# Will this change to a Trainium2 kernel pass its check?

The kernel runs 3 model parts in a row (gemma1b, dsv2, olmo1) on the 8 cores of one Trainium2 chip. It is written with Tile and Bass and kept as a source tree under src/, which a build step joins into one file. The check builds it, runs it in the instruction-level simulator with the race detector on, and compares the outputs with a reference. The source before the change passes.

## The change

~~~diff
--- a/src/olmo1/config.py
+++ b/src/olmo1/config.py
@@ -1,4 +1,4 @@
 BATCH, D, PAIRS = 48, 2048, 96
 SCALE = 0.088388348
-CHUNK = 16
+CHUNK, PLACES = 16, 4
 
--- a/src/olmo1/inputs.py
+++ b/src/olmo1/inputs.py
@@ -1,8 +1,8 @@
 from src.common.stream import tiles
-from src.olmo1.config import CHUNK
+from src.olmo1.config import CHUNK, PLACES
 def load_keys(k, chunk, after):
     h, b = divmod(CHUNK * chunk, 48)
-    k.m["keys", chunk] = k.stream.load(k.sb["o_keys"][:, chunk % 2], k.ins["olmo1_k_past"][b : b + CHUNK, h, :, :].rearrange("b s e -> s b e"), after)
+    k.m["keys", chunk] = k.stream.load(k.sb["o_keys"][:, chunk % PLACES], k.ins["olmo1_k_past"][b : b + CHUNK, h, :, :].rearrange("b s e -> s b e"), after)
 def load_projection(k, i, k0, k1, after):
     out, name = k.sb["o_w"][:, k0:k1, 256 * i : 256 * i + 256], "qkv"[i]
     k.m.setdefault(("o_w", i), []).append(k.stream.load(out, tiles(k.ins[f"olmo1_w_{name}"], k0, k1), after))
--- a/src/olmo1/keys.py
+++ b/src/olmo1/keys.py
@@ -1,10 +1,10 @@
 from src.common.ops import act_copy, copy, turn
-from src.olmo1.config import CHUNK
+from src.olmo1.config import CHUNK, PLACES
 def turn_half(k, chunk, part, bank, on_act):
     sb = k.sb
     k.pe.wait(k.m["keys", chunk], k.banks.free[bank])
     for i in range(8):
-        t = turn(k, k.banks.turn(bank, 128, 128, 128 * i), sb["o_keys"][:, chunk % 2, 8 * part + i, :], k.c["ident"], mark=i == 7)
+        t = turn(k, k.banks.turn(bank, 128, 128, 128 * i), sb["o_keys"][:, chunk % PLACES, 8 * part + i, :], k.c["ident"], mark=i == 7)
     k.m["keys read", chunk] = t
     pair = CHUNK * chunk + 8 * part
     out, src = sb["o_kT"][:, pair : pair + 8, :].rearrange("p a s -> p (a s)"), k.banks.turn(bank, 128, 1024)
--- a/src/olmo1/plan.py
+++ b/src/olmo1/plan.py
@@ -3,7 +3,7 @@
     row = k.sb.row
     row("B", 0, ("o_kT", [128, 96, 128], BF), ("o_w", [128, 16, 768], BF))
     row("B", 24576 + 8192, ("y2_all", [48, 8, 256], BF))
-    row("C", 0, ("o_keys", [128, 2, 16, 128], BF))
+    row("C", 0, ("o_keys", [128, 4, 16, 128], BF))
     at = row("C", 0, ("o_v0", [128, 64, 128], BF), ("y1T", [128, 8, 2, 48], BF), ("o_c", [128, 16, 48], BF), ("o_sq", [128, 16, 48], BF),
              ("o_mix", [128, 8, 2, 48], BF))
     assert at <= 22656
--- a/src/schedule.py
+++ b/src/schedule.py
@@ -91,9 +91,7 @@
     d_inputs.load_tiles(k, "w_lift", 0, 4)
     d_inputs.load_tiles(k, "w_o", 0, 16)
     d_inputs.pad(k, done)
-    for name, tiles in (("gate", (0, 4, 8, 12)), ("up", (0, 4))):
-        for k0 in tiles:
-            d_inputs.load_up(k, name, k0, k0 + 4, done)
+    d_inputs.load_up(k, "gate", 0, 4, done)
 UP = ((0, 2), (1, 3))
 def gemma1b_down(k, g, banks=(0, 1, 2)):
     for c in range(3):
@@ -113,13 +111,12 @@
     act_tables.use(k, "exp")
     gemma1b_down(k, 1, (7, 4, 5))
     fold.fold_lift(k)
-    late(0), late(1)
+    late(0), late(1), late(2)
     finish.start(k, 0, 7)
-    late(2)
+    late(3)
     finish.end(k, 0, 4)
-    late(3)
+    late(4)
     finish.send(k, 0, 5)
-    late(4)
     finish.start(k, 1, 6)
     late(5)
     finish.end(k, 1, 7)
@@ -144,8 +141,12 @@
 def turn_keys(k, banks, *halves):
     for n in halves:
         o_keys.turn_half(k, n // 2, n % 2, banks[n % 2], n % 2 == 1)
-        if n % 2 and n // 2 < 4:
-            o_inputs.load_keys(k, n // 2 + 2, k.m["keys read", n // 2])
+def stream_for_mlp(k):
+    for name, first in (("gate", 4), ("up", 0)):
+        for k0 in range(first, 16, 4):
+            d_inputs.load_up(k, name, k0, k0 + 4, k.m["yr", 0])
+    d_inputs.load_down(k, k.m["folded"])
+    k.m["kT free"] = k.m["up done", 2]
 def dsv2_attention(k):
     project.latents(k, 0, 4)
     project.rotate_keys(k, 0, 3)
@@ -156,15 +157,13 @@
     project.rotate_keys(k, 1, 3)
     queries(k, 1, (5, 6, 7))
     finish.rows(k, 1, (0, 1))
-    for k0 in (8, 12):
-        d_inputs.load_up(k, "up", k0, k0 + 4, k.m["kvT", 1])
-    d_inputs.load_down(k, k.m["folded"])
-    k.m["kT free"] = k.m["up done", 2]
     lift_half(k, 0, (4, 5, 2, 3))
     d_attend.scores(k, 0, 0, 6)
     d_attend.scores(k, 0, 1, 7)
     d_attend.softmax(k, 0, (6, 7))
     lift_half(k, 1, (4, 5, 0, 1))
+    for chunk, free in ((0, k.m["query", 1, 1]), (1, k.m["query", 1, 1]), (2, [k.m["kn", 1, 1], k.m["d_v", 1]])):
+        o_inputs.load_keys(k, chunk, free)
     d_attend.turn_probs(k, 0, 0, 2)
     d_attend.turn_probs(k, 0, 1, 3)
     d_attend.mix(k, 0, 0, 6)
@@ -172,6 +171,7 @@
     d_attend.scores(k, 1, 0, 4)
     d_attend.scores(k, 1, 1, 5)
     d_attend.softmax(k, 1, (4, 5))
+    turn_keys(k, (0, 1), 0)
     finish.start(k, 2, 0)
     finish.end(k, 2, 1)
     d_attend.turn_probs(k, 1, 0, 2)
@@ -179,27 +179,26 @@
     d_attend.mix(k, 1, 0, 6)
     d_attend.mix(k, 1, 1, 7)
     finish.rows(k, 2, (0, 1))
-    for c in (0, 1):
-        o_inputs.load_keys(k, c, [k.m["query", 1, 1], k.m["down", 2]])
-    warm(k, 6, 2)
+    turn_keys(k, (2, 3), 1, 2, 3)
     d_out.w_o(k, 0, 4)
     d_out.residual(k, 0, 4)
-    turn_keys(k, (6, 7), 0)
+    turn_keys(k, (6, 7), 4)
     d_out.send(k, 0, 0)
     d_out.w_o(k, 1, 5)
+    for chunk in (3, 4, 5):
+        o_inputs.load_keys(k, chunk, k.m["d_out", 1] if chunk == 3 else k.m["keys read", chunk - 4])
     d_out.residual(k, 1, 5)
-    turn_keys(k, (6, 7), 1)
+    turn_keys(k, (6, 7), 5)
     d_out.send(k, 1, 1)
-    turn_keys(k, (6, 7), 2, 3)
+    turn_keys(k, (6, 7), 6, 7)
     o_project.prepare(k)
     d_mlp.zero_rows(k)
 def stream_for_olmo1(k):
     for i in range(3):
         for k0 in (0, 8):
-            o_inputs.load_projection(k, i, k0, k0 + 8, k.m["xg", 0] if i + k0 == 0 else ())
-    free = [k.m["d_out", 1], k.m["xg", 1]]
+            o_inputs.load_projection(k, i, k0, k0 + 8, ())
     for part in (2, 3, 4):
-        o_inputs.load_values(k, part, free)
+        o_inputs.load_values(k, part, k.m["keys read", part] if part < 4 else ())
 def dsv2_mlp_and_olmo1(k):
     up = lambda g, j: d_mlp.up_tile(k, g, j, UP[j % 2])
     def down(g, *quads, banks=(0, 1, 2, 3)):
@@ -212,14 +211,16 @@
     d_mlp.act(k, 0)
     up(1, 0)
     down(0, 0, 1, 2, 3, banks=(4, 5, 6, 7))
-    turn_keys(k, (4, 5), 4, 5)
+    turn_keys(k, (4, 5), 8, 9)
     up(1, 1)
-    turn_keys(k, (4, 5), 6, 7)
+    turn_keys(k, (4, 5), 10, 11)
     up(1, 2)
     d_mlp.finish(k, 0, 6)
     o_project.send(k)
     up(1, 3)
-    turn_keys(k, (4, 5), 8, 9)
+    for part in (0, 1):
+        o_inputs.load_values(k, part, k.m["keys read", part + 4])
+    o_inputs.load_wo(k, k.m["y1b", 0])
     up(1, 4)
     up(1, 5)
     d_mlp.act(k, 1)
@@ -232,14 +233,9 @@
         o_project.project(k, i, 5)
     o_project.token_scales(k, 4)
     down(1, 2, 3)
-    turn_keys(k, (6, 7), 10)
+    o_inputs.load_values(k, 5, k.m["d_y", 1].read)
     o_project.rotate(k, 4, 5)
-    turn_keys(k, (6, 7), 11)
     up(2, 1)
-    for part in (0, 1):
-        o_inputs.load_values(k, part, k.m["keys read", 5])
-    o_inputs.load_wo(k, k.m["y1b", 0])
-    o_inputs.load_values(k, 5, k.m["d_y", 1].read)
     o_attend.scores(k, 0, 96, 4)
     up(2, 2)
     o_attend.turn_scores(k, 4, 5, 6)
@@ -266,6 +262,7 @@
     gemma1b_out(k)
     stream_for_dsv2(k)
     gemma1b_mlp(k)
+    stream_for_mlp(k)
     dsv2_attention(k)
     stream_for_olmo1(k)
     dsv2_mlp_and_olmo1(k)
~~~

## Review

The change widens o_keys from two to four places in row C, moves key, value and weight loads, and edits schedule.py. Which files does src/ hold?

~~~text
$ wc -l src/*
    1 src/NAME
  206 src/build.py
    3 src/common/act_tables.py
   37 src/common/arena.py
   10 src/common/banks.py
   71 src/common/consts.py
   28 src/common/exchange.py
   17 src/common/finished.py
   34 src/common/kit.py
   29 src/common/lanes.py
   23 src/common/norms.py
   28 src/common/ops.py
   23 src/common/softmax.py
   16 src/common/stream.py
    7 src/common/warm.py
   32 src/dsv2/attend.py
    9 src/dsv2/config.py
   42 src/dsv2/fold.py
   31 src/dsv2/inputs.py
   37 src/dsv2/lift.py
   56 src/dsv2/mlp.py
   47 src/dsv2/out.py
   29 src/dsv2/plan.py
   53 src/dsv2/project.py
    9 src/dsv2/rows.py
   39 src/gemma1b/attend.py
    9 src/gemma1b/config.py
   38 src/gemma1b/finish.py
   48 src/gemma1b/inputs.py
   61 src/gemma1b/mlp.py
   43 src/gemma1b/out.py
   28 src/gemma1b/plan.py
   57 src/gemma1b/qkv.py
   18 src/gemma1b/tables.py
   45 src/gemma1b/turn_x.py
   32 src/main.py
   57 src/olmo1/attend.py
    3 src/olmo1/config.py
   14 src/olmo1/inputs.py
   14 src/olmo1/keys.py
   19 src/olmo1/out.py
   17 src/olmo1/plan.py
   46 src/olmo1/project.py
  275 src/schedule.py
 1741 total
~~~

The directory listing shows src/common/stream.py with 16 lines, which the changed loads use. Which queue and semaphore does a load take, and what does its third argument, the wait, do?

~~~text
$ cat -n src/common/stream.py | sed -n '1,16p'
1	from src.common.lanes import Mark
2	def tiles(dram, k0, k1, p=128):
3	    return dram[p * k0 : p * k1, :].rearrange("(k p) c -> p k c", p=p)
4	class Stream:
5	    def __init__(self, k, depth=16):
6	        self.k, self.depth, self.count = k, depth, 0
7	        self.ring = [k.tc.alloc_semaphore(f"stream{i}") for i in range(depth)]
8	    def load(self, out, in_, after=()):
9	        sp = self.k.sp
10	        sp.wait(after)
11	        turn, slot = divmod(self.count, self.depth)
12	        self.count += 1
13	        if turn:
14	            sp.wait(Mark(self.ring[slot], 16 * turn))
15	        sp.eng.dma_start(out=out, in_=in_).then_inc(self.ring[slot], 16)
16	        return Mark(self.ring[slot], 16 * (turn + 1))
~~~

The directory listing shows src/olmo1/plan.py with 17 lines, edited by the change. Where do o_keys, the o_v tiles, o_w and o_kT lie after the change, and what lies beside them?

~~~text
$ cat -n src/olmo1/plan.py | sed -n '1,17p'
1	from src.common.kit import BF, F32
2	def place(k):
3	    row = k.sb.row
4	    row("B", 0, ("o_kT", [128, 96, 128], BF), ("o_w", [128, 16, 768], BF))
5	    row("B", 24576 + 8192, ("y2_all", [48, 8, 256], BF))
6	    row("C", 0, ("o_keys", [128, 2, 16, 128], BF))
7	    at = row("C", 0, ("o_v0", [128, 64, 128], BF), ("y1T", [128, 8, 2, 48], BF), ("o_c", [128, 16, 48], BF), ("o_sq", [128, 16, 48], BF),
8	             ("o_mix", [128, 8, 2, 48], BF))
9	    assert at <= 22656
10	    row("D", 36864, ("o_v1", [128, 16, 128], BF))
11	    at = row("D", 46272, ("o_v2", [128, 16, 128], BF), ("o_wo", [128, 16, 256], BF))
12	    assert at == 58560
13	    at = row("D", 40960, ("o_e", [96, 128], F32), ("o_p", [96, 128], BF), ("o_pT", [128, 96], BF), ("o_qk", [128, 4, 48], BF),
14	             ("o_vT", [128, 96], F32), ("o_q", [128, 96], BF), ("o_qxk", [128, 96], F32))
15	    assert at <= 43712
16	    row("D", 25600, ("o_cg", [128, 16, 48], BF))
17	    row("D", 31232, ("o_s", [128, 96], F32))
~~~

The directory listing shows src/dsv2/plan.py with 29 lines, whose tiles live while the moved key loads now run. Which dsv2 tiles lie in row C and row B, at which offsets?

~~~text
$ cat -n src/dsv2/plan.py | sed -n '1,29p'
1	from src.common.kit import BF, F32
2	from src.dsv2.config import FF, GROUPS, PAD
3	def place(k):
4	    row = k.sb.row
5	    row("C", 0, ("d_wq", [128, 9, 384], BF), ("d_wkv", [128, 9, 192], BF), ("d_lift", [128, 4, 512], BF), ("d_wo", [128, 16, 256], BF),
6	        ("d_down", [128, 6, 2048], BF))
7	    row("C", 27264, ("d_wq_raw", [128, 16, 384], BF), ("d_wkv_raw", [128, 16, 192], BF))
8	    row("A", 0, ("d_gate", [128, 16 * FF + PAD], BF), ("d_up", [128, 16 * FF + PAD], BF))
9	    at = row("D", 43712, *((f"yr{h}", [128, 8, 11, 16], BF) for h in (0, 1)),
10	             *((f"kvT{h}", [128, 512], BF) for h in (0, 1)), *((f"kv_src{h}", [128, 64], BF) for h in (0, 1)),
11	             *((f"k_raw{h}", [128, 128], BF) for h in (0, 1)))
12	    at = row("D", at, ("qn", [128, 2, 256], BF), ("q_raw", [128, 256], BF), ("q_rot", [128, 256], BF), ("d_t1", [128, 128], F32),
13	        ("d_t2", [128, 128], F32), ("d_cosT", [128, 256], BF), ("d_sinT", [128, 256], BF), ("d_mix_src", [128, 2, 128], BF),
14	        ("k_rot", [128, 256], BF), ("kn", [128, 2, 256], BF), ("fold", [128, 384], F32))
15	    assert k.sb.at["fold"] == 58304 and at <= 60096
16	    row("D", 60096, ("x2", [128, 2, 256], F32))
17	    row("D", 0, ("lat_sq0", [128, 4, 128], BF), ("lat_r0", [128, 128], F32), ("d_prob0", [128, 2, 128], F32), ("d_probn0", [128, 2, 128], BF),
18	        ("d_probT0", [128, 2, 128], BF), ("d_v", [128, 2, 256], BF), ("d_mix0", [128, 8, 2, 128], BF))
19	    row("D", 8704, ("lat_sq1", [128, 4, 128], BF), ("lat_r1", [128, 128], F32), ("d_probn1", [128, 2, 256], BF), ("d_probT1", [128, 2, 256], BF))
20	    row("D", 13312, ("d_mix1", [128, 8, 2, 128], BF))
21	    row("D", 17408, ("xg1", [128, 8, 258], BF), ("d_prob1", [128, 2, 256], F32))
22	    row("D", 27136, ("xg0", [128, 8, 258], BF), ("xg_src", [128, 2, 258], BF))
23	    row("D", 12288, ("x2_sq", [128, 2, 256], BF))
24	    row("D", 0, ("r2", [128, 256], F32), ("d_a", [128, 6, 128], BF))
25	    row("D", 3584, ("y1_tok", [128, 2, 256], BF), *((f"d_hid{g}", [128, 6, n], BF) for g, (_, n) in enumerate(GROUPS)), ("y1b", [128, 2, 256], BF))
26	    row("D", 8704, *((f"d_y_src{g}", [128, 8, 2, n], BF) for g, (_, n) in enumerate(GROUPS)))
27	    for g, place_ in enumerate((58560, 43712, 32768)):
28	        row("D", place_, (f"d_y_dst{g}", [128, 8, 2, GROUPS[g][1]], BF))
29	    row("B", 24576, ("y1_all0", [128, 8, 256], BF), ("y1_all1", [128, 8, 256], BF))
~~~

The directory listing shows src/gemma1b/plan.py with 28 lines, whose tiles are live when stream_for_dsv2 loads. Which gemma1b tiles lie in the rows that the gate, up and key loads write?

~~~text
$ cat -n src/gemma1b/plan.py | sed -n '1,28p'
1	from src.common.kit import BF, F32
2	from src.gemma1b.config import EACH, FF, GROUPS, KT, OWN, PAD
3	BLOCK = 8704
4	def place(k):
5	    row = k.sb.row
6	    row("A", 0, ("x_tok", [128, 3, 1152], BF), ("xT", [128, 9, 384], BF), ("w_k", [128, 9, 256], BF), ("w_v", [128, 9, 256], BF),
7	        ("w_q", [128, 9, 256], BF), ("w_o", [128, 8, 1152], BF))
8	    row("B", 0, ("w_gate", [128, KT * FF + PAD], BF), ("w_up", [128, KT * FF + PAD], BF), ("w_down", [128, 7, 1152], BF))
9	    row("C", 22656, ("junk", [128, 3, 1152], BF), ("x48", [48, 1152], BF))
10	    at = row("D", 0, ("mask", [128, 2, 384], BF), ("cos", [128, 3, 128], BF), ("sin", [128, 3, 128], BF), ("head_gains", [1, 512], BF),
11	             ("ck", [128, 3, 256], F32), ("sk", [128, 3, 256], F32), ("cq", [128, 2, 256], F32), ("sq", [128, 2, 256], F32),
12	             ("kT", [128, 2, 384], BF), ("qT", [128, 2, 192], BF), ("v", [128, 3, 256], BF), ("t1", [128, 2, 256], F32),
13	             ("t2", [128, 2, 256], F32), ("kr", [128, 2, 256], BF), ("prob", [128, 2, 384], F32), ("probn", [128, 2, 384], BF),
14	             ("probT", [128, 3, 192], BF))
15	    at = row("D", at, ("mix_src", [128, 8, 2, 24], BF), ("mix", [128, 8, 2, 24], BF), ("cos_q", [128, 2, 128], BF), ("sin_q", [128, 2, 128], BF))
16	    assert at <= 32768
17	    at = row("D", 32768, ("xo", [128, KT, OWN], BF), ("x1", [128, KT, OWN], F32))
18	    for slot in (0, 1):
19	        at = row("D", at, (f"nsq{slot}", [128, KT, EACH], BF), (f"yg{slot}", [128, KT, EACH], F32), (f"x1g{slot}", [128, KT, EACH], F32))
20	    for g in range(GROUPS):
21	        at = row("D", at, (f"h_src{g}", [128, KT, EACH], BF), (f"yr_src{g}", [128, KT + 2, EACH], BF))
22	    at = row("D", at, ("y0_tok", [16, 1152], BF))
23	    assert at <= 43712
24	    for g in range(GROUPS):
25	        row("D", BLOCK * g, (f"hT{g}", [128, 8, KT, EACH], BF), (f"hid{g}", [128, 7, 128], BF), (f"y_src{g}", [128, 8, KT, EACH], BF),
26	            (f"y_dst{g}", [128, 8, KT, EACH], BF))
27	    row("D", BLOCK * 2 + 2304 + 1792, ("gate2", [128, 7, 128], BF))
28	    row("D", BLOCK * GROUPS, ("act1", [128, 2, 128], BF))
~~~

dsv2/plan.py places d_lift at 10368 to 14464 in row C, under o_keys places 2 and 3. Hazard: chunk 2 overwrites d_lift while lift.py still reads it. Which instructions set kn 1 1 and d_v 1, and which reads do they follow?

~~~text
$ cat -n src/dsv2/lift.py | sed -n '1,37p'
1	from src.common.kit import ACT, ALU, F32
2	from src.common.norms import column_sums
3	from src.common.ops import activate, mm, rsqrt, tt
4	def _latents(k, g, j):
5	    return k.sb[f"kvT{g}"][:, 128 * j : 128 * j + 128]
6	def latent_squares(k, g):
7	    k.m["lat_sq", g] = []
8	    for j in range(4):
9	        out, x = k.sb[f"lat_sq{g}"][:, j, :], _latents(k, g, j)
10	        lane = (k.act, k.dve)[j % 2]
11	        lane.wait(k.m["kvT", g])
12	        k.m["lat_sq", g].append(tt(lane, out, x, x, ALU.mult) if j % 2 else activate(k, out, x, ACT.Square))
13	def keys(k, g, h, bank):
14	    w = k.sb["d_lift"][:].rearrange("p k (h c) -> p k h c", h=2)
15	    k.pe.wait(k.m["kvT", g], k.m["d_lift"], k.banks.free[bank])
16	    for j in range(4):
17	        k.m["lifted", g, h] = mm(k, k.banks.acc(bank, 128, 128), w[:, j, h, 0:128], _latents(k, g, j), j == 0, j == 3, mark=j == 3)
18	def latent_scales(k, g, bank):
19	    sb, sq = k.sb, k.sb[f"lat_sq{g}"]
20	    rows, scale = sb.tiny(f"lat_rows{g}", [128, 1], F32), sb[f"lat_r{g}"]
21	    sums, _ = column_sums(k, bank, [sq[:, j, :] for j in range(4)], sb["over512"][:], [k.m["lat_sq", g], k.m["over512"]])
22	    for j in range(4):
23	        v = mm(k, k.banks.acc(bank, 128, 1, 128), sq[:, j, :], sb["over512"][:, 0:1], j == 0, j == 3, mark=j == 3)
24	    k.act.wait(v, k.m["eps"])
25	    k.m["lat_r", g] = rsqrt(k, scale[:], scale[:], sums, 1.0, sb["eps"][:])
26	    k.m["lat_rows", g] = k.banks.free[bank] = rsqrt(k, rows[:], rows[:], k.banks.acc(bank, 128, 1, 128), 1.0, sb["eps"][:])
27	def scale_keys(k, g, h, bank):
28	    k.dve.wait(k.m["lifted", g, h], k.m["lat_r", g])
29	    out = k.sb["kn"][:, h, 128 * g : 128 * g + 128]
30	    k.m["kn", g, h] = k.banks.free[bank] = tt(k.dve, out, k.banks.acc(bank, 128, 128), k.sb[f"lat_r{g}"][:], ALU.mult)
31	def values(k, g, bank):
32	    w = k.sb["d_lift"][:].rearrange("p k (h c) -> p k h c", h=2)
33	    k.pe.wait(k.m["kvT", g], k.m["d_lift"], k.banks.free[bank])
34	    for j in range(4):
35	        t = mm(k, k.banks.acc(bank, 128, 256), _latents(k, g, j), w[:, j, :, 128:256], j == 0, j == 3, mark=j == 3)
36	    k.act.wait(t, k.m["lat_rows", g])
37	    k.m["d_v", g] = k.banks.free[bank] = activate(k, k.sb["d_v"][:, g, :], k.banks.acc(bank, 128, 256), ACT.Copy, scale=k.sb[f"lat_rows{g}"][:])
~~~

dsv2/plan.py places d_wo at 14464 to 22656 in row C, under o_keys place 3, and o_v1 lost the wait on xg 1. Hazard: chunk 3 overwrites d_wo before w_o reads it. What does d_out 1 mark, and what sets xg?

~~~text
$ cat -n src/dsv2/out.py | sed -n '1,47p'
1	import concourse.bass as bass
2	from src.common.kit import ALU, F32, I32, X
3	from src.common.norms import over_tokens, squares
4	from src.common.ops import copy, mm, rsqrt, tt
5	from src.dsv2.config import YT
6	def _cols(g):
7	    return slice(128 * g, 128 * g + 128)
8	def w_o(k, g, bank):
9	    sb = k.sb
10	    k.pe.wait(k.m["d_mix", g], k.m["loaded", "d_wo"], k.banks.free[bank])
11	    for m in (0, 1):
12	        for j in range(16):
13	            k.m["d_out", g] = mm(k, k.banks.acc(bank, 128, 128, 128 * m), sb["d_wo"][:, j, 128 * m : 128 * m + 128],
14	                                 sb[f"d_mix{g}"][:, j // 2, j % 2, :], j == 0, j == 15, mark=j == 15)
15	def residual(k, g, bank):
16	    sb, dve = k.sb, k.dve
17	    shape = lambda a: a.rearrange("p (r o t) -> p r o t", r=8, o=1)
18	    dve.wait(k.m["d_out", g], k.m["gains"])
19	    for m in (0, 1):
20	        x = sb[f"yr{g}"][:, :, bass.ds((k.dve_pid * 2 + m) % YT, 1), :]
21	        a = tt(dve, shape(sb["x2"][:, m, _cols(g)]), shape(k.banks.acc(bank, 128, 128, 128 * m)), x, ALU.add)
22	    k.banks.free[bank] = k.m["x2", g] = a
23	    dve.wait(a)
24	    e = tt(dve, sb["xg_src"][:, g, 0:256].rearrange("p (m t) -> p m t", m=2), sb["x2"][:, :, _cols(g)], over_tokens(k.g["d_m"], 128), ALU.mult)
25	    k.m["xg_src", g] = e
26	    k.m["x2_sq", g] = squares(k, sb["x2"][:, :, _cols(g)], a, sb["x2_sq"][:, :, _cols(g)])
27	def send(k, g, bank):
28	    sb = k.sb
29	    k.pe.wait(k.m["x2_sq", g], k.m["ones"], k.banks.free[bank])
30	    for m in (0, 1):
31	        t = mm(k, k.banks.acc(bank, 128, 1), sb["x2_sq"][:, m, _cols(g)], sb["ones"][:, 0:1], m == 0, m == 1, mark=m == 1)
32	    k.dve.wait(t)
33	    a = k.banks.free[bank] = copy(k.dve, sb["xg_src"].bitcast(F32)[:, g, 128:129], k.banks.acc(bank, 128, 1))
34	    before = [k.m["y0b", 2], k.m["y0_rows", 2].read] if g else []
35	    k.m["xg", g] = k.exchange.gather(sb[f"xg{g}"].bitcast(I32)[:], sb["xg_src"].bitcast(I32)[:, g, :], "R p c -> S p R c", after=[a, k.m["xg_src", g], *before])
36	def token_scales(k, g, bank):
37	    sb = k.sb
38	    total, scale = sb.tiny(f"x2_total{g}", [128, 1], F32), sb.tiny(f"x2_scale{g}", [128, 1], F32)
39	    k.dve.wait(k.m["xg", g])
40	    parts = sb[f"xg{g}"].bitcast(F32)[:, :, 128:129].rearrange("p r c -> p c r")
41	    a = k.dve.done(k.nc.vector.tensor_reduce(out=total[:], in_=parts, axis=X, op=ALU.add))
42	    k.act.wait(a, k.m["eps"])
43	    a = rsqrt(k, scale[:], scale[:], total[:], 1.0 / 2048, sb["eps"][:])
44	    k.pe.wait(a, k.m["ident_f"], k.banks.free[bank])
45	    t = mm(k, k.banks.acc(bank, 128, 128), scale[:].to_broadcast([128, 128]), sb["ident_f"][:], True, True, mark=True)
46	    k.dve.wait(t)
47	    k.m["r2", g] = k.banks.free[bank] = copy(k.dve, sb["r2"][:, _cols(g)], k.banks.acc(bank, 128, 128))
~~~

The schedule moves finish.start, end and send of gemma1b group 0 against late tiles, and loads now wait on yr 0. Where does finish.py set yr?

~~~text
$ cat -n src/gemma1b/finish.py | sed -n '1,38p'
1	from src.common.kit import ALU, F32, I32
2	from src.common.norms import squares, token_scale
3	from src.common.ops import act_copy, tt, turn
4	from src.gemma1b.config import EACH, KT
5	from src.gemma1b.mlp import total
6	from src.gemma1b.out import norm_end, norm_start, own
7	def start(k, g, bank):
8	    y, ready = total(k, g, bank)
9	    k.banks.free[bank] = norm_start(k, g, y, ready, k.g["g_m2"])
10	def y0_of(k, g):
11	    return k.sb[f"yr_src{g}"][:, 0:9, :]
12	def end(k, g, bank):
13	    sb, y = k.sb, y0_of(k, g)
14	    a = norm_end(k, g, bank)
15	    k.dve.wait(a)
16	    k.m["y0b", g] = k.m["norm free", g % 2] = tt(k.dve, y, sb[f"yg{g % 2}"][:], sb["x1"][:, :, own(g)], ALU.add)
17	    if g < 2:
18	        k.m["y0 sq", g] = squares(k, y, k.m["y0b", g], sb[f"nsq{g % 2}"][:])
19	def send(k, g, bank):
20	    sb, src = k.sb, k.sb[f"yr_src{g}"]
21	    ones = [sb["twos"][:] if kt < 7 else sb["ones"][:] for kt in range(KT)]
22	    ready = [k.m["y0 sq", g], k.m["twos"]]
23	    scale = src.bitcast(F32)[:].rearrange("p a b -> p (a b)")[:, 72:88]
24	    a = k.m["norm free", g % 2] = token_scale(k, sb[f"nsq{g % 2}"][:], ready, scale, 2048, bank, ones)
25	    k.m["yr", g] = k.exchange.gather(sb[f"yr{g}"].bitcast(I32)[:].rearrange("p r a b -> p r (a b)"), src.bitcast(I32)[:].rearrange("p a b -> p (a b)"),
26	                                      "R p f -> S p R f", after=[a, k.m["y0b", g]])
27	def rows(k, g, banks):
28	    sb, done, before = k.sb, [], k.m.get("y0 read")
29	    k.pe.wait(k.m["y0b", g])
30	    for b, k0, k1 in ((banks[0], 0, 5), (banks[1], 5, 9)):
31	        k.pe.wait(k.banks.free[b])
32	        for kt in range(k0, k1):
33	            t = turn(k, k.banks.turn(b, EACH, 128, 128 * (kt - k0)), y0_of(k, g)[:, kt, :], k.c["ident"], mark=kt == k1 - 1)
34	        k.act.wait(t, before)
35	        e = k.banks.free[b] = act_copy(k, sb["y0_tok"][:, 128 * k0 : 128 * k1], k.banks.turn(b, EACH, 128 * (k1 - k0)))
36	        done.append(e)
37	    k.m["y0_rows", g] = k.exchange.gather(k.out_rows[g][:, :, :], sb["y0_tok"][:], "R p f -> S R p f", after=done)
38	    k.m["y0 read"] = k.m["y0_rows", g].read
~~~

stream.py waits in issue order on sp. The diff of inputs.py shows load_keys and load_projection but not load_values and load_wo. Which place does each value part take, and how do its marks combine?

~~~text
$ cat -n src/olmo1/inputs.py | sed -n '1,14p'
1	from src.common.stream import tiles
2	from src.olmo1.config import CHUNK
3	def load_keys(k, chunk, after):
4	    h, b = divmod(CHUNK * chunk, 48)
5	    k.m["keys", chunk] = k.stream.load(k.sb["o_keys"][:, chunk % 2], k.ins["olmo1_k_past"][b : b + CHUNK, h, :, :].rearrange("b s e -> s b e"), after)
6	def load_projection(k, i, k0, k1, after):
7	    out, name = k.sb["o_w"][:, k0:k1, 256 * i : 256 * i + 256], "qkv"[i]
8	    k.m.setdefault(("o_w", i), []).append(k.stream.load(out, tiles(k.ins[f"olmo1_w_{name}"], k0, k1), after))
9	def load_values(k, part, after):
10	    h, b = divmod(CHUNK * part, 48)
11	    out = k.sb["o_v0"][:, CHUNK * part : CHUNK * part + CHUNK, :] if part < 4 else k.sb[f"o_v{part - 3}"][:]
12	    k.m.setdefault("o_v", []).append(k.stream.load(out, k.ins["olmo1_v_past"][b : b + CHUNK, h, :, :].rearrange("b s e -> s b e"), after))
13	def load_wo(k, after):
14	    k.m["o_wo"] = k.stream.load(k.sb["o_wo"][:], tiles(k.ins["olmo1_w_o"], 0, 16), after)
~~~

The directory listing shows src/common/exchange.py with 28 lines; yr and d_y likely come from it. Which engine issues an exchange, how are semaphores counted, and what does a read mark mean?

~~~text
$ cat -n src/common/exchange.py | sed -n '1,28p'
1	from concourse import mybir
2	from src.common.lanes import Mark
3	F32 = mybir.dt.float32
4	class Exchange:
5	    def __init__(self, k):
6	        self.k, self.sends = k, 0
7	        self.all_read = []
8	    def _send(self, after, out, in_, **word):
9	        pool = self.k.pool
10	        pool.wait(after)
11	        n, self.sends = self.sends, self.sends + 1
12	        arrived, read = self.k.tc.alloc_semaphore(f"arrived{n}"), self.k.tc.alloc_semaphore(f"read{n}")
13	        trigger = pool.eng.remote_dma_broadcast_einops(out, in_, remote_sem=arrived, local_sem=read, **word)
14	        mark = Mark(arrived, trigger.ins.remote_sem_inc())
15	        mark.read = Mark(read, pool.eng.remote_dma_broadcast_local_sem_inc)
16	        mark.ready = after
17	        self.all_read.append(mark.read)
18	        return mark
19	    def prime(self):
20	        sb = self.k.sb
21	        if "prime_src" not in sb.tensors:
22	            self.k.m["prime_src"] = self.k.pool.done(self.k.nc.gpsimd.memset(sb.tiny("prime_src", [128, 2], F32)[:], 0.0))
23	        landing = sb.tiny(f"prime{self.sends}", [128, 8, 2], F32)
24	        self.all_read.append(self.gather(landing[:], sb["prime_src"][:], "R p c -> S p R c", after=[self.k.m["prime_src"]]))
25	    def gather(self, out, in_, word, after=()):
26	        return self._send(after, out, in_, repeat=word)
27	    def scatter(self, out, in_, word, after=()):
28	        return self._send(after, out, in_, rearrange=word)
~~~

The marks close chunks 2 and 3 against d_lift and d_wo. In out.py line 34, xg 1 waits for y0_rows 2 read, and o_v1 lost its wait on xg 1. How large are OWN, EACH and KT, so where does y0_tok lie?

~~~text
$ cat -n src/gemma1b/config.py | sed -n '1,9p'
1	TOKENS, D, HEAD, FF = 384, 1152, 256, 864
2	KT = 9
3	OWN = 48
4	EPS = 1e-6
5	SCALE = 0.0625
6	WINDOW = 256
7	HIDDEN = [(128 * j, min(128, FF - 128 * j)) for j in range(7)]
8	PAD = 128 * 7 - FF
9	GROUPS, EACH = 3, 16
~~~

exchange.py gives each send a read mark and an arrival mark. The load of o_v1 must follow the read of y0_tok by the last y0_rows send. Which lines of src/ wait for y0_rows, y0 read or any read mark, and on which engine?

~~~text
$ grep -rnE 'y0_rows|y0 read|y0_tok|\.read\b|all_read|\"xg\"' src
src/main.py:22:    k.out_rows = [nc.dram_tensor(f"y0_rows{g}", [8, 16, 1152], BF, addr_space="Shared") for g in range(3)]
src/gemma1b/plan.py:22:    at = row("D", at, ("y0_tok", [16, 1152], BF))
src/gemma1b/finish.py:28:    sb, done, before = k.sb, [], k.m.get("y0 read")
src/gemma1b/finish.py:35:        e = k.banks.free[b] = act_copy(k, sb["y0_tok"][:, 128 * k0 : 128 * k1], k.banks.turn(b, EACH, 128 * (k1 - k0)))
src/gemma1b/finish.py:37:    k.m["y0_rows", g] = k.exchange.gather(k.out_rows[g][:, :, :], sb["y0_tok"][:], "R p f -> S R p f", after=done)
src/gemma1b/finish.py:38:    k.m["y0 read"] = k.m["y0_rows", g].read
src/schedule.py:199:            o_inputs.load_projection(k, i, k0, k0 + 8, k.m["xg", 0] if i + k0 == 0 else ())
src/schedule.py:200:    free = [k.m["d_out", 1], k.m["xg", 1]]
src/schedule.py:242:    o_inputs.load_values(k, 5, k.m["d_y", 1].read)
src/schedule.py:260:    for name, arrival in (("y0_rows0", k.m["y0_rows", 0]), ("y0_rows1", k.m["y0_rows", 1]), ("y0_rows2", k.m["y0_rows", 2]), ("y1_all0", k.m["y1_rows", 0])):
src/schedule.py:274:    k.pool.wait(k.exchange.all_read)
src/common/exchange.py:7:        self.all_read = []
src/common/exchange.py:15:        mark.read = Mark(read, pool.eng.remote_dma_broadcast_local_sem_inc)
src/common/exchange.py:17:        self.all_read.append(mark.read)
src/common/exchange.py:24:        self.all_read.append(self.gather(landing[:], sb["prime_src"][:], "R p c -> S p R c", after=[self.k.m["prime_src"]]))
src/dsv2/mlp.py:6:    k.pe.wait(k.m["d_pad"], k.m[w], k.m["xg", h], k.banks.free[bank])
src/dsv2/attend.py:13:    k.act.wait(k.m["y", 2].read if g else None)
src/dsv2/attend.py:29:    k.act.wait(t, k.m["d_mix", 0].read if g else None)
src/dsv2/out.py:34:    before = [k.m["y0b", 2], k.m["y0_rows", 2].read] if g else []
src/dsv2/out.py:35:    k.m["xg", g] = k.exchange.gather(sb[f"xg{g}"].bitcast(I32)[:], sb["xg_src"].bitcast(I32)[:, g, :], "R p c -> S p R c", after=[a, k.m["xg_src", g], *before])
src/dsv2/out.py:39:    k.dve.wait(k.m["xg", g])
~~~

o_v1 and y0_tok share 800 bytes of row D in partitions 0 to 15, and the grep over src/ shows y0_rows 2 read waited only through pool. Does the check report this pair?

## Verdict

1. o_keys grows to four 4096-byte places. Chunk 2 waits for kn 1 1 and d_v 1, chunk 3 for d_out 1, so d_lift and d_wo are read. Chunks 4 and 5, and value parts 0 to 3, wait for keys read of their place. So these loads are closed.
2. Value part 4 is o_v1, row D 36864 to 40960. y0_tok starts at 32768 + 864 + 1728 + 2 x 1440 + 3 x 640 = 40160 and is 2304 bytes long: they share 40160 to 40960.
3. The y0_rows 2 send reads y0_tok (finish.py line 37). Before, o_v1 waited for xg 1, whose send waits for y0_rows 2 read (out.py lines 34 and 35).
4. Now part 4 is given an empty wait (its ring slot aside). Ahead of it on sp are, among others, d_out 1 and keys read 0 to 3, all PE marks; in the lines read none of them follows y0_rows 2 read. On this core the load may overwrite y0_tok while the send still reads it. This weighs most: a data race. How the detector treats a send's source was not read.

Forecast: data race.

## The check

~~~text
tile_stack_gemma1b_dsv2_olmo1.py: 42 modules, 1575 lines
E   concourse.bass_interp.WorkerRaceCondition: Worker process crashed during simulation: 2 (exit code 1), 3 (exit code 1), 6 (exit code 1), 7 (exit code 1), 8 (exit code 1)
E   Worker 2 raised bass_rust.RaceCondition: Single-core race (core 1)
E   WRITE(timed_kernel/o_v1_225) without proper synchronization with prior op READ(timed_kernel/y0_tok_140) that updates read16 to 16, but this WRITE only waited on read16 >= 0. The prior op reads the source of core 1's remote-DMA group 16: 7 of 8 directions arrived; core 1 semaphore 160: arrival value 4, this WRITE is ordered after 0; core 0 semaphore 160: arrival value 12, this WRITE is ordered after 0; core 7 semaphore 160: arrival value 12, this WRITE is ordered after 0; core 3 semaphore 160: arrival value 12, this WRITE is ordered after 0; core 6 semaphore 160: arrival value 16, this WRITE is ordered after 0; core 5 semaphore 160: arrival value 16, this WRITE is ordered after 0; core 2 semaphore 160: arrival value 16, this WRITE is ordered after 0 (semaphore values counted in increments since the start of the program). The current op is SDMA packets on HWDGE queue of SP (qSPDynamicHW) engines 0,1,2,3,4,5,6,7,8,9,10,11,12,13,14,15 (#56 on engine 0).
E   Prior Instruction I-2375 :  PL RemoteDMABroadcastHostgenTriggerAnt wait:S[lane_act]>=111 out=[dt.bfloat16@y0_rows2_set:[[1, 1], [1, 147456]]] in=[dt.bfloat16@timed_kernel/y0_tok_140_set:[[1152, 16], [1, 1152]]] contiguous_bytes=2304 remote_sem=160 remote_sem_name=arrived16 local_sem_update=SyncUpdate(sync_type='semaphore', id=161, ant_name='read16', update_mode='sem-add-imm', update_value=16, update_reg=None) src_stride_d=0 src_stride_i=262144 src_stride_j=0 dst_stride_s=36864 dst_stride_i=2304 dst_stride_j=0 dim_i=16 dim_j=1 dst_shared=True cce=0 cce_dtype=0 replica_group_size=8 port_peer_only=False  layer=timed_kernel
E   Current Instruction I-2586 :  SP DMACopy wait:S[stream8]>=48 out=[dt.bfloat16@timed_kernel/o_v1_225_set:[[2048, 128], [128, 16], [1, 128]]] in=[dt.bfloat16@olmo1_v_past_set+540672:[[128, 128], [32768, 16], [1, 128]]] queue=qSPDynamicHW mode=Copy oob_is_err=True cce_op=AluOpType.bypass single_packet=False ant_dge_precooked=True  update:S[stream8]+=16 layer=timed_kernel
E   Prior READ AP: PhysicalAccessPattern(ap=[[1152, 16], [1, 1152]], offset=0, dtype=dt.bfloat16, dynamic_ap_info=None, memref='timed_kernel/y0_tok_140', memsetref='timed_kernel/y0_tok_140_set', shape_register=None, bass_ap=None)
E   Current WRITE AP: PhysicalAccessPattern(ap=[[2048, 128], [128, 16], [1, 128]], offset=0, dtype=dt.bfloat16, dynamic_ap_info=None, memref='timed_kernel/o_v1_225', memsetref='timed_kernel/o_v1_225_set', shape_register=None, bass_ap=None)
E   Shadow view of prior READ:1136
E   Shadow view of current WRITE:1523
E   Prior Instruction Traceback:
E     File "test_sim_stack_gemma1b_dsv2_olmo1.py", line 1161, in test_tile_stack_gemma1b_dsv2_olmo1
E       _rtest()
E     File "test_sim_stack_gemma1b_dsv2_olmo1.py", line 867, in test_tile_stack_gemma1b_dsv2_olmo1
E       _ret = tile_stack_gemma1b_dsv2_olmo1_kernel(tc, ins, outs)
E     File "src/main.py:25, in tile_stack_gemma1b_dsv2_olmo1_kernel
E       schedule__run(k)
E     File "src/schedule.py:266, in schedule__run
E       schedule__dsv2_attention(k)
E     File "src/schedule.py:181, in schedule__dsv2_attention
E       gemma1b_finish__rows(k, 2, (0, 1))
E     File "src/gemma1b/finish.py:37, in gemma1b_finish__rows
E       k.m["y0_rows", g] = k.exchange.gather(k.out_rows[g][:, :, :], sb["y0_tok"][:], "R p f -> S R p f", after=done)
E     File "src/common/exchange.py:26, in gather
E       return self._send(after, out, in_, repeat=word)
E     File "src/common/exchange.py:13, in _send
E       trigger = pool.eng.remote_dma_broadcast_einops(out, in_, remote_sem=arrived, local_sem=read, **word)
E     File "concourse/bass.py", line 830, in remote_dma_broadcast_einops
E   Current Instruction Traceback:
E     File "test_sim_stack_gemma1b_dsv2_olmo1.py", line 1161, in test_tile_stack_gemma1b_dsv2_olmo1
E       _rtest()
E     File "test_sim_stack_gemma1b_dsv2_olmo1.py", line 867, in test_tile_stack_gemma1b_dsv2_olmo1
E       _ret = tile_stack_gemma1b_dsv2_olmo1_kernel(tc, ins, outs)
E     File "src/main.py:25, in tile_stack_gemma1b_dsv2_olmo1_kernel
E       schedule__run(k)
E     File "src/schedule.py:267, in schedule__run
E       schedule__stream_for_olmo1(k)
E     File "src/schedule.py:201, in schedule__stream_for_olmo1
E       olmo1_inputs__load_values(k, part, k.m["keys read", part] if part < 4 else ())
E     File "src/olmo1/inputs.py:12, in olmo1_inputs__load_values
...
E     File "src/common/stream.py:15, in load
E       sp.eng.dma_start(out=out, in_=in_).then_inc(self.ring[slot], 16)
E   caused by RuntimeError: in instruction I-2586: OpDebugInfo(OpDebugInfoData { op_name: None, tensorizer_id: None, filename: Some("tile_stack_gemma1b_dsv2_olmo1.py"), lineno: Some(144), bass_funcname: Some("common_stream__Stream.load"), kernel_name: Some("test_tile_stack_gemma1b_dsv2_olmo1:timed_kernel"), 
E   (The other workers' errors are in this exception's `raised`, and on stderr.)
1 failed
~~~

## Finding the cause

The run answered that the check reports this pair: o_v1 is written while the y0_rows 2 send may still read y0_tok, with read16 waited only to 0. Workers 2, 3, 6, 7 and 8 raised. Does check.log name any other tile or semaphore in a race?

~~~text
$ grep -rnE 'Race|without proper|Worker [0-9]+ raised' check.log
33:bass_rust.RaceCondition: Single-core race (core 7)
101:bass_rust.RaceCondition: Single-core race (core 1)
169:bass_rust.RaceCondition: Single-core race (core 2)
237:bass_rust.RaceCondition: Single-core race (core 6)
305:bass_rust.RaceCondition: Single-core race (core 5)
369:E   concourse.bass_interp.WorkerRaceCondition: Worker process crashed during simulation: 2 (exit code 1), 3 (exit code 1), 6 (exit code 1), 7 (exit code 1), 8 (exit code 1)
370:E   Worker 2 raised bass_rust.RaceCondition: Single-core race (core 1)
371:E   WRITE(timed_kernel/o_v1_225) without proper synchronization with prior op READ(timed_kernel/y0_tok_140) that updates read16 to 16, but this WRITE only waited on read16 >= 0. The prior op reads the source of core 1's remote-DMA group 16: 7 of 8 directions arrived; core 1 semaphore 160: arrival value 4, this WRIT
~~~

The run named src/schedule.py line 201 as the place of the load that races. Which exact lines of stream_for_olmo1 does the changed file hold, and what does the part 4 load wait for?

~~~text
$ cat -n src/schedule.py | sed -n '174,240p'
174	    turn_keys(k, (0, 1), 0)
175	    finish.start(k, 2, 0)
176	    finish.end(k, 2, 1)
177	    d_attend.turn_probs(k, 1, 0, 2)
178	    d_attend.turn_probs(k, 1, 1, 3)
179	    d_attend.mix(k, 1, 0, 6)
180	    d_attend.mix(k, 1, 1, 7)
181	    finish.rows(k, 2, (0, 1))
182	    turn_keys(k, (2, 3), 1, 2, 3)
183	    d_out.w_o(k, 0, 4)
184	    d_out.residual(k, 0, 4)
185	    turn_keys(k, (6, 7), 4)
186	    d_out.send(k, 0, 0)
187	    d_out.w_o(k, 1, 5)
188	    for chunk in (3, 4, 5):
189	        o_inputs.load_keys(k, chunk, k.m["d_out", 1] if chunk == 3 else k.m["keys read", chunk - 4])
190	    d_out.residual(k, 1, 5)
191	    turn_keys(k, (6, 7), 5)
192	    d_out.send(k, 1, 1)
193	    turn_keys(k, (6, 7), 6, 7)
194	    o_project.prepare(k)
195	    d_mlp.zero_rows(k)
196	def stream_for_olmo1(k):
197	    for i in range(3):
198	        for k0 in (0, 8):
199	            o_inputs.load_projection(k, i, k0, k0 + 8, ())
200	    for part in (2, 3, 4):
201	        o_inputs.load_values(k, part, k.m["keys read", part] if part < 4 else ())
202	def dsv2_mlp_and_olmo1(k):
203	    up = lambda g, j: d_mlp.up_tile(k, g, j, UP[j % 2])
204	    def down(g, *quads, banks=(0, 1, 2, 3)):
205	        for n in quads:
206	            d_mlp.down(k, g, n // 2, n % 2, banks[n], n % 2 == 1)
207	    d_out.token_scales(k, 0, 5)
208	    act_tables.use(k, "silu")
209	    for j in range(6):
210	        up(0, j)
211	    d_mlp.act(k, 0)
212	    up(1, 0)
213	    down(0, 0, 1, 2, 3, banks=(4, 5, 6, 7))
214	    turn_keys(k, (4, 5), 8, 9)
215	    up(1, 1)
216	    turn_keys(k, (4, 5), 10, 11)
217	    up(1, 2)
218	    d_mlp.finish(k, 0, 6)
219	    o_project.send(k)
220	    up(1, 3)
221	    for part in (0, 1):
222	        o_inputs.load_values(k, part, k.m["keys read", part + 4])
223	    o_inputs.load_wo(k, k.m["y1b", 0])
224	    up(1, 4)
225	    up(1, 5)
226	    d_mlp.act(k, 1)
227	    act_tables.use(k, "exp")
228	    o_project.center(k, 4)
229	    d_out.token_scales(k, 1, 5)
230	    up(2, 0)
231	    down(1, 0, 1)
232	    for i in range(3):
233	        o_project.project(k, i, 5)
234	    o_project.token_scales(k, 4)
235	    down(1, 2, 3)
236	    o_inputs.load_values(k, 5, k.m["d_y", 1].read)
237	    o_project.rotate(k, 4, 5)
238	    up(2, 1)
239	    o_attend.scores(k, 0, 96, 4)
240	    up(2, 2)
~~~

check.log holds five RaceCondition headings, for cores 1, 2, 5, 6 and 7, and the printed lines name the pair, o_v1 against y0_tok, for core 1; line 201 of src/schedule.py gives part 4 an empty wait. The read mark of the y0_rows 2 send is set in finish.py line 37 before that load. Does the check pass when part 4 waits for that mark?

The message names a WRITE of o_v1, the load of value part 4 from src/schedule.py line 201, against the READ of y0_tok by the third y0_rows send (src/gemma1b/finish.py line 37, reached from schedule.py line 181), whose read16 goes to 16 while the write waited for 0. o_v1 covers bytes 36864 to 40960 of row D and y0_tok starts at 40160, so 800 bytes are shared in partitions 0 to 15. Before the change part 4 waited for xg 1, whose send follows y0_rows 2 read (src/dsv2/out.py lines 34 and 35). The change gives parts 2 and 3 their keys read marks but part 4 an empty tuple; the load itself waits for stream8 at 48 and nothing makes it wait for read16 at 16: the send may still be reading.

~~~diff
--- a/src/schedule.py
+++ b/src/schedule.py
@@ -198,7 +198,7 @@
         for k0 in (0, 8):
             o_inputs.load_projection(k, i, k0, k0 + 8, ())
     for part in (2, 3, 4):
-        o_inputs.load_values(k, part, k.m["keys read", part] if part < 4 else ())
+        o_inputs.load_values(k, part, k.m["keys read", part] if part < 4 else k.m["y0_rows", 2].read)
 def dsv2_mlp_and_olmo1(k):
     up = lambda g, j: d_mlp.up_tile(k, g, j, UP[j % 2])
     def down(g, *quads, banks=(0, 1, 2, 3)):
~~~

The race between o_v1 and y0_tok should go away, because sp waits for read16 at 16 before the part 4 load. The send runs on pool and waits for no load of sp behind part 4, so no cycle should arise. The check likely passes.

~~~text
tile_stack_gemma1b_dsv2_olmo1.py: 42 modules, 1575 lines
Relative error of output 0 in the simulator: 4.993e-03
Relative error of output 1 in the simulator: 6.618e-03
Relative error of output 2 in the simulator: 7.546e-03
1 passed
~~~

## Why

In src/schedule.py, stream_for_olmo1 loads value part 4 into o_v1, bytes 36864 to 40960 of row D; y0_tok starts at 40160, so the two share 800 bytes in partitions 0 to 15. The third y0_rows send (src/gemma1b/finish.py line 37) reads y0_tok and brings read16 to 16. The change gave part 4 an empty wait, and the check raised RaceCondition: the write of o_v1 had waited on read16 only to 0. With one edit, part 4 waiting for y0_rows 2 read, the check passed, so the runs isolate this missing order.

Here the o_v1 load raced when nothing ordered it after that send's read of y0_tok, and held when it waited for that read mark or, before the change, for xg 1, whose send waits for that mark.

Read before the verdict: src/common/stream.py:1-16, src/olmo1/plan.py:1-17, src/dsv2/plan.py:1-29, src/gemma1b/plan.py:1-28, src/dsv2/lift.py:1-37, src/dsv2/out.py:1-47, src/gemma1b/finish.py:1-38, src/olmo1/inputs.py:1-14, src/common/exchange.py:1-28, src/gemma1b/config.py:1-9.
